# Will this change to a Trainium2 kernel pass its check?

The kernel runs 3 model parts in a row (starcoder3, gmlpb, pe) on the 8 cores of one Trainium2 chip. It is written with Tile and Bass and kept as a source tree under src/, which a build step joins into one file. The check builds it, runs it in the instruction-level simulator with the race detector on, and compares the outputs with a reference. The source before the change passes.

## The change

~~~diff
--- a/src/common/fold.py
+++ b/src/common/fold.py
@@ -1,23 +1,36 @@
-def fold(s, got, p, arrived, ring, extra=()):
-    pe, n, ident = s.pe, got.shape[2], s.c["ident"]
+from src.common.kit import ALU
+MIDDLE = 64
+def build(s):
+    pool, comb = s.pool, s.comb
+    mark = pool.mark(pool.e.memset(comb, 0.0))
+    t = comb[:, MIDDLE : MIDDLE + 16]
+    for r in range(8):
+        pool.wait(mark)
+        mark = pool.mark(pool.e.affine_select(out=t, in_=t, compare_op=ALU.not_equal, fill=1.0, base=-16 * r, pattern=[[-1, 16]], channel_multiplier=1))
+    s.m["comb"] = mark
+def window(s, i, rows):
+    return s.comb[:, MIDDLE - 16 * i : MIDDLE - 16 * i + rows]
+def fold(s, got, tiles, rows, arrived, ring, residual, ready):
+    pe, n = s.pe, got.shape[2]
     b, ps = ring.take(pe)
-    for lhsT, rhs, ready in extra:
-        pe.wait(ready)
-        pe.e.matmul(ps[:p, :n], lhsT=lhsT, rhs=rhs, start=lhsT is extra[0][0], stop=False)
+    o = ps[:rows, :n]
+    pe.wait(ready, s.m["comb"])
+    pe.e.matmul(o, lhsT=s.c["ident"][:rows, :rows], rhs=residual, start=True, stop=False)
     pe.wait(arrived)
-    for r in range(8):
-        last = pe.e.matmul(ps[:p, :n], lhsT=ident[:p, :p], rhs=got[:p, r], start=not extra and r == 0, stop=r == 7)
-    return b, ps[:p, :n], pe.mark(last)
-def fold_halves(s, got, p, n, arrived, ring, bias):
-    pe, ident = s.pe, s.c["ident"]
+    for i in tiles:
+        last = pe.e.matmul(o, lhsT=window(s, i, rows), rhs=got[:, i], start=False, stop=i == tiles[-1])
+    return b, o, pe.mark(last)
+def fold_halves(s, got, tiles, n, arrived, ring, bias):
+    pe, rows = s.pe, 16 * len(tiles)
     ones, row, ready = bias
     b, ps = ring.take(pe)
     pe.wait(ready)
     for h in range(2):
-        pe.e.matmul(ps[64 * h : 64 * h + p, :n], lhsT=ones, rhs=row[:, h * n : (h + 1) * n], start=True, stop=False)
+        pe.e.matmul(ps[64 * h : 64 * h + rows, :n], lhsT=ones[:, :rows], rhs=row[:, h * n : (h + 1) * n], start=True, stop=False)
     pe.wait(*arrived)
-    for r in range(8):
+    for i in tiles:
         for h in range(2):
-            last = pe.e.matmul(ps[64 * h : 64 * h + p, :n], lhsT=ident[:p, :p], rhs=got[:p, r, h * n : (h + 1) * n], start=False, stop=r == 7)
+            o = ps[64 * h : 64 * h + rows, :n]
+            last = pe.e.matmul(o, lhsT=window(s, i, rows), rhs=got[:, i, h * n : (h + 1) * n], start=False, stop=i == tiles[-1])
     return b, ps, pe.mark(last)
 
--- a/src/gmlp/order.py
+++ b/src/gmlp/order.py
@@ -9,7 +9,7 @@
         enter.norm_in(s, b, x, ready)
         fill(s, 2)
         if b == 0:
-            down.own(s, 0, 64, 80, s.down_ring, s.act)
+            down.own(s, 0, range(4, 5), s.down_ring, s.act)
         enter.turn(s, b, ring)
         enter.project(s, b, big)
         if b == 0:
--- a/src/pe/mlp.py
+++ b/src/pe/mlp.py
@@ -1,7 +1,7 @@
 from src.common.fold import fold_halves
 from src.common.kit import ALU, ACT
 from src.pe.config import N, T, D, TILES
-def up(s, ring, between):
+def up(s, ring):
     pe, act, dve, blocks = s.pe, s.act, s.dve, []
     for m in range(4):
         b, ps = ring.take(pe)
@@ -9,8 +9,6 @@
         for k in range(8):
             last = pe.e.matmul(ps[:, :T], lhsT=s.ew["w_up"][:, k, m * 128 : (m + 1) * 128], rhs=s.eh2[:, k], start=k == 0, stop=k == 7)
         blocks.append((b, ps[:, :T], pe.mark(last)))
-        if m == 1:
-            between()
     rstd, shift = s.espread[:, 0], s.espread[:, 1]
     dve.wait(*s.m["spread"], s.m["egw"])
     for m, (b, ps, done) in enumerate(blocks):
@@ -39,11 +37,11 @@
             mark = clock.mark(clock.e.copy(out, ps) if clock is s.act else clock.e.tensor_copy(out, ps))
             ring.give(b, mark)
             marks.append(mark)
-        s.m["egot", j] = s.exchange.scatter(f"edn{j}", s.egot[:48, :, j * 512 : (j + 1) * 512], s.epart[:, :, j * 512 : (j + 1) * 512], "R (S p) i f -> S (i p) R f", marks)
+        s.m["egot", j] = s.exchange.scatter(f"edn{j}", s.egot[:, :, j * 512 : (j + 1) * 512], s.epart[:, :, j * 512 : (j + 1) * 512], "R (S p) i f -> S (R p) i f", marks)
 def own(s, ring):
     dve, marks = s.dve, []
     bias = (s.c["ones"][96:97, :48], s.rows_c[96:97, :], s.m["ebd"])
-    b, ps, mark = fold_halves(s, s.egot[:48], 48, 512, [s.m["egot", 0], s.m["egot", 1]], ring, bias)
+    b, ps, mark = fold_halves(s, s.egot, range(TILES), 512, [s.m["egot", 0], s.m["egot", 1]], ring, bias)
     dve.wait(mark, s.m["els_m"], s.m["ex2s"], *s.m["down_over"])
     out = s.all2[:, :].rearrange("(i s p) f -> s i p f", s=8, p=16)
     for j in range(2):
--- a/src/pe/order.py
+++ b/src/pe/order.py
@@ -10,7 +10,7 @@
     enter.own_columns(s, s.pid["pool"])
     plan.store_y1(s)
     enter.normalise(s, [B(i) for i in (1, 2, 3, 4)])
-    for j in (1, 2, 3):
+    for j in (1, 2, 3, 4):
         down.send(s, j, after=s.m["all1", 0])
     big, small = B(1, 2), B(3, 4)
     sr, tr, mr = B(6, 7), B(3, 4), B(5)
@@ -19,7 +19,6 @@
     v = qkv.block(s, "w_v", big)
     qkv.evacuate(s, "w_q", q, big, small)
     qkv.evacuate(s, "w_v", v, big, small)
-    down.send(s, 4)
     for u in range(9):
         if u < 6:
             attend.scores(s, u, sr)
@@ -34,22 +33,24 @@
     attend.send(s)
     fill(s, 99)
     s.m["down_over"] = [(s.pe, s.pe.n)]
-    for j in (1, 2):
-        down.own(s, j, 0, 80, B(0, 5), s.act)
-    down.send_rows(s, 1)
+    own = lambda j: down.own(s, j, range(5), B(0), s.act)
+    own(1)
+    out.weight_sums(s, B(4))
     for t in range(3):
         out.tile(s, t, B(1, 2))
     out.send_stats(s)
     out.send_x2(s, B(3))
-    for j in (3, 4):
-        down.own(s, j, 0, 80, B(0, 5), s.act)
+    down.send(s, 5)
+    own(2)
+    down.send_rows(s, 1)
+    own(3)
+    out.statistics(s, [B(6), B(7)])
+    mlp.up(s, B(1, 2, 3, 4))
+    out.send_residual(s)
+    own(4)
     down.send_rows(s, 2)
-    down.send(s, 5, after=s.m["eh2"])
-    out.weight_sums(s, B(4))
-    mlp.up(s, B(1, 2, 3, 4), lambda: out.statistics(s, [B(6), B(7)]))
-    out.send_residual(s)
     mlp.down(s, B(4, 5, 6, 7))
-    down.own(s, 5, 0, 80, B(0), s.act)
+    own(5)
     down.send_rows(s, 3)
     mlp.own(s, B(1, 2))
 
--- a/src/pe/plan.py
+++ b/src/pe/plan.py
@@ -20,7 +20,7 @@
     s.ehid = a.take("ehid", [128, 4, T])
     s.ehn = Ring([a.take(f"ehn{i}", [128, 128]) for i in range(2)])
     s.ejunk = region(s, "F", 24 * 1024 + 1792).take("ejunk", [128, 128])
-    s.epart, s.egot, s.y2 = b.take("epart", [128, TILES, D]), b.take("egot", [128, 8, D]), b.take("y2", [48, D])
+    s.epart, s.egot, s.y2 = b.take("epart", [128, TILES, D]), b.take("egot", [128, TILES, D]), b.take("y2", [48, D])
     s.elm = region(s, "E", 28672).take("elm", [48, D])
     s.ebo = region(s, "F", 24 * 1024 + 1536).take("ebo", [1, 128])
     s.all2 = s.nc.dram_tensor("all2", [T, D], s.y2.dtype)
--- a/src/schedule.py
+++ b/src/schedule.py
@@ -31,9 +31,10 @@
     consts.place(s, g)
     vectors.place(s, g)
     s.cos, s.sin = g.take("cos", [128, 640]), g.take("sin", [128, 640])
+    s.comb = g.take("comb", [128, 144])
     s.eps, s.bq_scaled = g.take("eps", [128, 1], F32), g.take("bq_scaled", [128, 3], F32)
     s.ga, s.ba = g.take("ga", [128, 24]), g.take("ba", [128, 24])
-    early = s.early = region(s, "A")
+    early = s.early = region(s, "B", 28 * 1024)
     s.wide = [early.take(f"wide{i}", [128, 5, 128]) for i in range(2)]
     s.raw_tables = [early.take(n + "_raw", [128, 5, 64]) for n in ("cos", "sin")]
     first.place(s)
--- a/src/star/down.py
+++ b/src/star/down.py
@@ -10,10 +10,9 @@
     one = e.take("part1", [128, TILES, 1024])
     s.bd80 = region(s, "E").take("bd80", [80, D])
     s.part = [region(s, "E", 10240).take("part0", [128, TILES, 512]), one, e.take("part2", [128, TILES, 1536])]
-    s.got = [region(s, "G", s.xown_byte).take("got0", [80, 8, 512])]
-    s.got += [region(s, "D", 8192 * j).take(f"got{j + 1}", [80, 8, 512]) for j in range(3)]
-    s.got += [region(s, "E").take("got4", [80, 8, 512])]
-    s.got += [region(s, "B", 24576).take("got5", [80, 8, 512])]
+    s.got = [region(s, "G", s.xown_byte).take("got0", [128, TILES, 512])]
+    d = region(s, "D")
+    s.got += [d.take(f"got{j}", [128, TILES, 512]) for j in range(1, 6)]
     s.y0 = region(s, "C").take("y0", [80, D])
     s.all0 = [s.nc.dram_tensor(f"all0_{r}", [640, 512 * n], s.y0.dtype) for r, (_, n) in enumerate(ROWS)]
 def load(s, after):
@@ -48,19 +47,17 @@
     at = slice(512 * (j - first), 512 * (j - first) + 512)
     marks = [m for (jj, t), m in s.m["partial", g].items() if jj == j and t0 <= t < t0 + n]
     if (j, t0) == (0, 0):
-        marks.append(s.exchange.signal("free0", [s.m["residual_sent"], *s.m["h_read"]]))
-    if j == 4:
-        marks.append(s.exchange.signal("free4", s.m["part_sent", 1]))
-    out = s.got[j][16 * t0 : 16 * (t0 + n)]
-    mark = s.exchange.scatter(f"dn{j}_{t0}", out, s.part[g][:, t0 : t0 + n, at], "R (S p) i f -> S (i p) R f", [*marks, after])
+        marks.append(s.exchange.signal("free", [s.m["residual_sent"], *s.m["h_read"]]))
+    tiles = slice(t0, t0 + n)
+    mark = s.exchange.scatter(f"dn{j}_{t0}", s.got[j][:, tiles], s.part[g][:, tiles, at], "R (S p) i f -> S (R p) i f", [*marks, after])
     s.m.setdefault(("got", j), []).append(mark)
     s.m.setdefault(("part_sent", g), []).append(s.exchange.read)
-def own(s, j, first, last, ring, clock):
-    js = slice(j * 512, (j + 1) * 512)
-    res = (s.c["ident"][:last, :last], s.x2s.rearrange("p R f -> p (R f)")[:last, js], s.m["x2b"])
-    b, ps, mark = fold(s, s.got[j], last, s.m["got", j], ring, [res])
+def own(s, j, tiles, ring, clock):
+    js, first, rows = slice(j * 512, (j + 1) * 512), 16 * tiles[0], 16 * (tiles[-1] + 1)
+    res = s.x2s.rearrange("p R f -> p (R f)")[:rows, js]
+    b, ps, mark = fold(s, s.got[j], tiles, rows, s.m["got", j], ring, res, s.m["x2b"])
     clock.wait(mark)
-    out, src = s.y0[first:last, js], ps[first:last]
+    out, src = s.y0[first:rows, js], ps[first:]
     done = clock.mark(clock.e.copy(out, src) if clock is s.act else clock.e.tensor_copy(out, src))
     ring.give(b, done)
     s.m["folded", j] = mark
--- a/src/star/order.py
+++ b/src/star/order.py
@@ -1,4 +1,4 @@
-from src.common import consts, rope, vectors
+from src.common import consts, fold, rope, vectors
 from src.common.clock import Count
 from src.common.kit import ACT
 from src.gmlp import plan as gplan
@@ -14,6 +14,7 @@
     s.act.e.activation(s.ln_small[:, 0, 43:44], s.eps, ACT.Sqrt)
     vectors.load(s)
     consts.build(s)
+    fold.build(s)
     s.turn_ring = B(5, 6, 7)
     first.stats(s, 0)
     first.sums_on_act(s, 2)
@@ -45,7 +46,7 @@
         if k == 16:
             s.m["tables"] = rope.tables(s, s.raw_tables, s.m["tables_raw"], 5, 64, True, s.wide, s.turn_ring, (s.cos, s.sin))
     out.load(s, s.pid["sp"])
-    up.load(s, 0, 12, [*s.m["tables"], (s.dve, s.m["xn", 4][1])])
+    up.load(s, 0, 12, [])
     s.m["rows_gone"] = [(s.dve, s.dve.n), (s.pe, s.pe.n)]
     first.gain(s, 1, 4)
     qkv.send_kv(s, 0, *accs[3], B(3))
@@ -136,7 +137,7 @@
     fill(s, 1)
     down.send(s, 0, 4, 1)
     fill(s, 2)
-    down.own(s, 0, 0, 64, s.down_ring, s.act)
+    down.own(s, 0, range(4), s.down_ring, s.act)
 def fill(s, n):
     for _ in range(n):
         j, t = next(s.bulk, (None, None))
~~~

## Review

The change moves got4 and got5 to region D, the early block to region B, and adds comb. Where in src/ are the regions defined?

~~~text
$ grep -rnE 'region\(s, |def region|regions' src
src/pe/plan.py:7:    f, a, c, b = region(s, "F"), region(s, "A"), region(s, "C", 6144), region(s, "B")
src/pe/plan.py:22:    s.ejunk = region(s, "F", 24 * 1024 + 1792).take("ejunk", [128, 128])
src/pe/plan.py:24:    s.elm = region(s, "E", 28672).take("elm", [48, D])
src/pe/plan.py:25:    s.ebo = region(s, "F", 24 * 1024 + 1536).take("ebo", [1, 128])
src/pe/plan.py:28:    g = region(s, "G", 2304, 4864)
src/pe/plan.py:31:    q = region(s, "G", s.xown_byte, s.xown_byte + 4096)
src/pe/plan.py:32:    r = region(s, "G", s.xown_byte + 8192, s.q_byte)
src/pe/plan.py:33:    s.ewide = [r.take("ewide0", [128, TILES, 128]), region(s, "A", 30592).take("ewide1", [128, TILES, 128])]
src/pe/plan.py:36:    s.etmp = Ring([region(s, "A", 3072 * i).take(f"etmp{i}", [128, 2, T], F32) for i in range(2)])
src/pe/plan.py:37:    s.espread = region(s, "A", 17408).take("espread", [128, 2, T], F32)
src/pe/plan.py:39:    s.ehilo, s.erows = q.take("ehilo", [128, TILES, 2, 2]), region(s, "A", 14336).take("erows", [2, 2, T])
src/schedule.py:30:    g = s.g = region(s, "G")
src/schedule.py:36:    early = s.early = region(s, "A")
src/common/plan.py:12:def region(s, span, first=0, last=None):
src/gmlp/plan.py:5:    f, c, a = region(s, "F"), region(s, "C", 6144), region(s, "A")
src/gmlp/plan.py:8:    d = region(s, "D")
src/gmlp/plan.py:10:    old = region(s, "G", s.xown_byte)
src/gmlp/plan.py:19:    s.rows_a, s.rows_c = d.take("rows_a", [128, 1024]), region(s, "D", 28672).take("rows_c", [128, 1024])
src/gmlp/plan.py:20:    s.y1 = region(s, "D", 27648).take("y1", [64, 512])
src/star/down.py:8:    s.wd = region(s, "B").take("wd", [128, 6, D])
src/star/down.py:9:    e = region(s, "E")
src/star/down.py:11:    s.bd80 = region(s, "E").take("bd80", [80, D])
src/star/down.py:12:    s.part = [region(s, "E", 10240).take("part0", [128, TILES, 512]), one, e.take("part2", [128, TILES, 1536])]
src/star/down.py:13:    s.got = [region(s, "G", s.xown_byte).take("got0", [80, 8, 512])]
src/star/down.py:14:    s.got += [region(s, "D", 8192 * j).take(f"got{j + 1}", [80, 8, 512]) for j in range(3)]
src/star/down.py:15:    s.got += [region(s, "E").take("got4", [80, 8, 512])]
src/star/down.py:16:    s.got += [region(s, "B", 24576).take("got5", [80, 8, 512])]
src/star/down.py:17:    s.y0 = region(s, "C").take("y0", [80, D])
src/star/first.py:7:    f, b, d = region(s, "F"), region(s, "B"), region(s, "D")
src/star/first.py:12:    s.ln_junk = region(s, "D", 18432).take("ln_junk", [128, D])
src/star/norm2.py:9:    t = region(s, "G", 2304, 2304 + 2560)
src/star/norm2.py:15:    s.h2 = region(s, "D").take("h2", [128, TILES, 8, 3, 128])
src/star/up.py:6:    s.wu = region(s, "A").take("wu", [128, 24, 768])
src/star/up.py:7:    q = region(s, "G", s.q_byte)
src/star/attend.py:7:    f = region(s, "F")
src/star/attend.py:11:    e = region(s, "E")
src/star/qkv.py:14:    s.x2s = region(s, "G", at).take("x2s", [80, 8, 384])
src/star/qkv.py:15:    c = region(s, "B", 18432)
src/star/out.py:6:    c, g = region(s, "C"), s.g
src/star/out.py:11:    tail = region(s, "F", 24 * 1024)
~~~

After the change, src/schedule.py puts early at B+28 KB and hands it on to first.place. What else does src/star/first.py place in early, B and D?

~~~text
$ cat -n src/star/first.py | sed -n '1,80p'
1	from src.common.banks import half
2	from src.common.clock import Ring
3	from src.common.kit import BF, F32, ALU, ACT
4	from src.common.plan import region
5	from src.star.config import N, TILES, D
6	def place(s):
7	    f, b, d = region(s, "F"), region(s, "B"), region(s, "D")
8	    s.x = Ring([f.take(f"xin{i}", [128, D]) for i in range(4)])
9	    s.wq = b.take("wq", [128, 24, 384])
10	    s.wk, s.wv = s.early.take("wk", [128, 24, 32]), s.early.take("wv", [128, 24, 32])
11	    s.hT = (d.take("hTa", [128, 24, 384]), d.take("hTb", [128, 24, 256]))
12	    s.ln_junk = region(s, "D", 18432).take("ln_junk", [128, D])
13	    s.ln_small = s.early.take("ln_small", [128, TILES, 44], F32)
14	def load_first(s):
15	    s.m["x"], s.m["wq"] = {}, []
16	    for t in range(3):
17	        _load_x(s, t)
18	    by_partition = lambda n: s.ins[N + n].rearrange("(p k) n -> p k n", p=128)
19	    s.m["wkv"] = [s.stream.load(t, by_partition(n)) for t, n in ((s.wk, "w_k"), (s.wv, "w_v"))]
20	    _load_wq(s, 0)
21	def load_rest(s):
22	    _load_x(s, 3)
23	    _load_wq(s, 1)
24	    _load_x(s, 4)
25	    _load_wq(s, 2)
26	    _load_wq(s, 3)
27	def _load_wq(s, g):
28	    k = slice(6 * g, 6 * g + 6)
29	    s.m["wq"] += [s.stream.load(s.wq[:, k], s.ins[N + "w_q"].rearrange("(p k) n -> p k n", p=128)[:, k])] * 6
30	def _load_x(s, t):
31	    i, slot, free = s.x.open()
32	    cuts = (0, D // 2, D) if t == 0 else (0, D)
33	    src = s.ins[N + "x"][t * 128 : (t + 1) * 128, :]
34	    s.m["x"][t] = (i, slot, [s.stream.load(slot[:, a:b], src[:, a:b], free) for a, b in zip(cuts, cuts[1:])])
35	def stats(s, t):
36	    dve, act, (_, x, loaded), sm = s.dve, s.act, s.m["x"][t], s.ln_small[:, t]
37	    for k in range(6):
38	        dve.wait(loaded[-1] if k > 2 else loaded[0])
39	        last = dve.e.bn_stats(sm[:, 6 * k : 6 * k + 6], x[:, k * 512 : (k + 1) * 512])
40	    dve.wait(dve.mark(last))
41	    mv = dve.mark(dve.e.bn_aggr(sm[:, 36:38], sm[:, 0:36].rearrange("p (a b) -> p a b", b=6)))
42	    act.wait(mv, s.m["eps"])
43	    s.m["ln_sd", t] = act.mark(act.e.activation(sm[:, 38:39], sm[:, 37:38], ACT.Sqrt, bias=s.eps, scale=1.0))
44	def sums_on_act(s, t):
45	    act, (_, x, loaded), sm = s.act, s.m["x"][t], s.ln_small[:, t]
46	    act.wait(*loaded)
47	    act.wait(act.mark(act.e.activation(s.ln_junk, x, ACT.Copy, accum_out=sm[:, 40:41])))
48	    s.m["ln_sums"] = act.mark(act.e.activation(s.ln_junk, x, ACT.Square, accum_out=sm[:, 41:42]))
49	def stats_from_sums(s, t):
50	    dve, act, sm = s.dve, s.act, s.ln_small[:, t]
51	    dve.wait(s.m["ln_sums"])
52	    dve.wait(dve.mark(dve.e.tensor_scalar(sm[:, 36:38], sm[:, 40:42], 1.0 / D, None, ALU.mult)))
53	    minus_var = dve.mark(dve.e.scalar_tensor_tensor(sm[:, 42:43], sm[:, 36:37], sm[:, 36:37], sm[:, 37:38], ALU.mult, ALU.subtract))
54	    act.wait(minus_var)
55	    s.m["ln_sd", t] = act.mark(act.e.activation(sm[:, 38:39], sm[:, 42:43], ACT.Sqrt, bias=s.eps, scale=-1.0))
56	def normalise(s, t):
57	    dve, (i, x, _), sm = s.dve, s.m["x"][t], s.ln_small[:, t]
58	    dve.wait(s.m["ln_sd", t])
59	    dve.wait(dve.mark(dve.e.reciprocal(sm[:, 39:40], sm[:, 38:39])))
60	    for piece in range(3):
61	        c = x[:, piece * 1024 : (piece + 1) * 1024]
62	        s.m["xn", t] = dve.mark(dve.e.tensor_scalar(c, c, sm[:, 36:37], sm[:, 39:40], ALU.subtract, ALU.mult))
63	def turn(s, t):
64	    i, x, _ = s.m["x"][t]
65	    for piece in range(3):
66	        last = _turn(s, t, piece, x.rearrange("p (q k) -> p k q", k=24), s.m["xn", t])
67	    s.x.give(i, last)
68	def _turn(s, t, piece, x, ready):
69	    b, ps = s.turn_ring.take(s.pe)
70	    s.pe.wait(ready, s.m["ident"])
71	    for k in range(8):
72	        last = s.pe.e.transpose(half(ps)[:, k * 128 : (k + 1) * 128], x[:, piece * 8 + k], s.c["ident"])
73	    done = s.pe.mark(last)
74	    p, c = (0, t) if t < 3 else (1, t - 3)
75	    out = s.hT[p][:, piece * 8 : piece * 8 + 8, c * 128 : (c + 1) * 128]
76	    clock = s.dve if piece == 2 and t in (1, 2) else s.act
77	    clock.wait(done, s.m["ln_sums"])
78	    src = half(ps).rearrange("p (k t) -> p k t", k=8)
79	    copied = clock.mark(clock.e.copy(out, src) if clock is s.act else clock.e.tensor_copy(out, src))
80	    s.turn_ring.give(b, copied)
~~~

first.py gives early wk, wv and ln_small after wide and the raw tables: 2560+1280+3072+896 = 7808 bytes (880 rounded up to 896), so B+28672 to B+36480. wq ends at B+18432. What does src/star/qkv.py place from B+18432, and when are wk and wv read?

~~~text
$ cat -n src/star/qkv.py | sed -n '1,80p'
1	from src.common import rope
2	from src.common.banks import half
3	from src.common.clock import Ring
4	from src.common.kit import F32, ALU, ACT
5	from src.common.plan import region
6	from src.common.vectors import col
7	from src.star.config import N, SCALE, T, PASSES
8	def place(s):
9	    g = s.g
10	    s.q, s.k, s.vT, s.v = (g.take(n, sh) for n, sh in (("q", [128, 3, T]), ("k", [128, T]), ("vT", [128, T]), ("v", [128, 5, 128])))
11	    at = g.at_ - g.first
12	    s.rope_s = Ring([g.take(f"rope_s{i}", [128, 384]) for i in range(4)])
13	    s.rope_a, s.rope_b = (Ring([g.take(f"rope_{n}{i}", [128, 384]) for i in range(2)]) for n in "ab")
14	    s.x2s = region(s, "G", at).take("x2s", [80, 8, 384])
15	    c = region(s, "B", 18432)
16	    s.wkv_own = c.take("wkv_own", [128, 24, 64])
17	    s.kv_own = [c.take(f"kv_own{p}", [128, n // 2]) for p, (_, n) in enumerate(PASSES)]
18	    s.kv_all = [c.take(f"kv_all{p}", [128, 2, 2, n // 2]) for p, (_, n) in enumerate(PASSES)]
19	def own_weights(s):
20	    s.dve.wait(*s.m["wkv"])
21	    for i, w in enumerate((s.wk, s.wv)):
22	        s.m["wkv_own"] = s.dve.mark(s.dve.e.tensor_copy(s.wkv_own[:, :, 32 * i : 32 * i + 32], w))
23	def _kv(s, p, k, ps):
24	    n = PASSES[p][1] // 2
25	    w = s.wkv_own[:, k]
26	    for h in range(2):
27	        last = s.pe.e.matmul(ps[64 * h : 64 * h + 64, :n], lhsT=w, rhs=s.hT[p][:, k, h * n : (h + 1) * n], start=k == 0, stop=k == 23)
28	    return last
29	def chunk(s, p, k, accs):
30	    pe = s.pe
31	    pe.wait(s.m["h", p][k], s.m["wkv_own"], s.m["wq"][k])
32	    n = PASSES[p][1]
33	    last = _kv(s, p, k, accs[3][1])
34	    if k == 23:
35	        s.m["kv", p] = pe.mark(last)
36	    for j in range(3):
37	        last = pe.e.matmul(accs[j][1][:, :n], lhsT=s.wq[:, k, j * 128 : (j + 1) * 128], rhs=s.hT[p][:, k], start=k == 0, stop=k == 23)
38	        if k == 23:
39	            s.m["acc", p, j] = pe.mark(last)
40	def block(s, p, j, ring):
41	    pe = s.pe
42	    n = PASSES[p][1]
43	    i, ps = ring.take(pe)
44	    for k in range(24):
45	        pe.wait(s.m["h", p][k])
46	        if j is None:
47	            last = _kv(s, p, k, ps)
48	        else:
49	            last = pe.e.matmul(ps[:, :n], lhsT=s.wq[:, k, j * 128 : (j + 1) * 128], rhs=s.hT[p][:, k], start=k == 0, stop=k == 23)
50	        if j is not None and k % 8 == 7 and k < 23:
51	            yield
52	    s.m[("kv", p) if j is None else ("acc", p, j)] = pe.mark(last)
53	    yield i, ps
54	def send_kv(s, p, i, ps, ring):
55	    n = PASSES[p][1] // 2
56	    s.dve.wait(s.m["kv", p])
57	    mark = s.dve.mark(s.dve.e.tensor_copy(s.kv_own[p], ps[:, :n]))
58	    ring.give(i, mark)
59	    def parts_of(rank):
60	        to = slice(32 * (rank % 4), 32 * (rank % 4) + 32)
61	        return [(s.kv_all[p][to, v, h], s.kv_own[p][64 * h + 32 * v : 64 * h + 32 * v + 32, :]) for v in range(2) for h in range(2)]
62	    s.m["kv_all", p] = s.exchange.to_group(f"kv{p}", parts_of, [mark])
63	    s.m["kv_read", p] = s.exchange.read
64	def receive_kv(s, p):
65	    act, (t0, n) = s.act, PASSES[p]
66	    act.wait(s.m["kv_all", p], s.m["vec"])
67	    whole = s.kv_all[p].rearrange("p v h t -> p v (h t)")
68	    slot, k = s.rope_s.take(act)
69	    mark = act.mark(act.e.activation(k[:, :n], whole[:, 0], ACT.Identity, bias=col(s, N + "b_k"), scale=1.0))
70	    s.m["raw_qk", p, None] = (slot, k, mark)
71	    s.m["vT", p] = act.mark(act.e.activation(s.vT[:, t0 : t0 + n], whole[:, 1], ACT.Identity, bias=col(s, N + "b_v"), scale=1.0))
72	def evacuate(s, p, j, i, ps, ring):
73	    n, act = PASSES[p][1], s.act
74	    act.wait(s.m["acc", p, j], s.m["vec"])
75	    slot, q = s.rope_s.take(act)
76	    mark = act.mark(act.e.activation(q[:, :n], ps[:, :n], ACT.Identity, bias=s.bq_scaled[:, j : j + 1], scale=SCALE))
77	    ring.give(i, mark)
78	    s.m["raw_qk", p, j] = (slot, q, mark)
79	def rotate(s, p, j, ring):
80	    slot, q, mark = s.m["raw_qk", p, j]
~~~

The qkv tiles in B are 3072, 384, 256, 1536 and 1024 bytes from 18432 if PASSES is 384 and 256, ending at 24704, below early's 28672. wk and wv are read by DVE at line 22. wd covers B in src/star/down.py, so what does its load wait for?

~~~text
$ cat -n src/star/down.py | sed -n '1,80p'
1	from src.common.fold import fold
2	from src.common.kit import ALU, rows
3	from src.common.plan import region
4	from src.star.config import N, CHUNKS, TILES, D
5	GROUPS = ((0, 1), (1, 2), (3, 3))
6	ROWS = ((0, 1), (1, 2), (3, 2), (5, 1))
7	def place(s):
8	    s.wd = region(s, "B").take("wd", [128, 6, D])
9	    e = region(s, "E")
10	    one = e.take("part1", [128, TILES, 1024])
11	    s.bd80 = region(s, "E").take("bd80", [80, D])
12	    s.part = [region(s, "E", 10240).take("part0", [128, TILES, 512]), one, e.take("part2", [128, TILES, 1536])]
13	    s.got = [region(s, "G", s.xown_byte).take("got0", [80, 8, 512])]
14	    s.got += [region(s, "D", 8192 * j).take(f"got{j + 1}", [80, 8, 512]) for j in range(3)]
15	    s.got += [region(s, "E").take("got4", [80, 8, 512])]
16	    s.got += [region(s, "B", 24576).take("got5", [80, 8, 512])]
17	    s.y0 = region(s, "C").take("y0", [80, D])
18	    s.all0 = [s.nc.dram_tensor(f"all0_{r}", [640, 512 * n], s.y0.dtype) for r, (_, n) in enumerate(ROWS)]
19	def load(s, after):
20	    s.m["bd80"] = s.stream.load(s.bd80, s.ins[N + "b_down"].partition_broadcast(80), after)
21	    s.m["wd"] = s.stream.slices(s.wd, rows(s.ins[N + "w_down"]), 1)
22	def send_residual(s):
23	    s.m["x2s"] = s.exchange.scatter("x2", s.x2s, s.x2, "R (S p) i f -> S (i p) R f", [s.m["x2", t] for t in range(TILES)])
24	    s.m["residual_sent"] = s.exchange.read
25	def add_bias(s):
26	    x = s.x2s.rearrange("p R f -> p (R f)")
27	    s.dve.wait(s.m["x2s"], s.m["bd80"])
28	    s.m["x2b"] = s.dve.mark(s.dve.e.tensor_tensor(x, x, s.bd80, ALU.add))
29	def partial(s, j, t, ring, clock):
30	    pe = s.pe
31	    g = next(i for i, (f, n) in enumerate(GROUPS) if f <= j < f + n)
32	    at = 512 * (j - GROUPS[g][0])
33	    c = next(i for i, (f, n) in enumerate(CHUNKS) if f <= t < f + n)
34	    b, ps = ring.take(pe)
35	    pe.wait(s.m["hid", c])
36	    for k in range(6):
37	        pe.wait(s.m["wd"][k])
38	        last = pe.e.matmul(ps, lhsT=s.hid[:, k, t * 128 : (t + 1) * 128], rhs=s.wd[:, k, j * 512 : (j + 1) * 512], start=k == 0, stop=k == 5)
39	    done = pe.mark(last)
40	    over = (s.m["mixall_read"], s.m.get("x2b"), s.m["part_sent", 0] if g == 2 else None)
41	    clock.wait(done, *over)
42	    out = s.part[g][:, t, at : at + 512]
43	    mark = clock.mark(clock.e.copy(out, ps) if clock is s.act else clock.e.tensor_copy(out, ps))
44	    ring.give(b, mark)
45	    s.m.setdefault(("partial", g), {})[j, t] = mark
46	def send(s, j, t0=0, n=TILES, after=None):
47	    g, first = next((i, f) for i, (f, w) in enumerate(GROUPS) if f <= j < f + w)
48	    at = slice(512 * (j - first), 512 * (j - first) + 512)
49	    marks = [m for (jj, t), m in s.m["partial", g].items() if jj == j and t0 <= t < t0 + n]
50	    if (j, t0) == (0, 0):
51	        marks.append(s.exchange.signal("free0", [s.m["residual_sent"], *s.m["h_read"]]))
52	    if j == 4:
53	        marks.append(s.exchange.signal("free4", s.m["part_sent", 1]))
54	    out = s.got[j][16 * t0 : 16 * (t0 + n)]
55	    mark = s.exchange.scatter(f"dn{j}_{t0}", out, s.part[g][:, t0 : t0 + n, at], "R (S p) i f -> S (i p) R f", [*marks, after])
56	    s.m.setdefault(("got", j), []).append(mark)
57	    s.m.setdefault(("part_sent", g), []).append(s.exchange.read)
58	def own(s, j, first, last, ring, clock):
59	    js = slice(j * 512, (j + 1) * 512)
60	    res = (s.c["ident"][:last, :last], s.x2s.rearrange("p R f -> p (R f)")[:last, js], s.m["x2b"])
61	    b, ps, mark = fold(s, s.got[j], last, s.m["got", j], ring, [res])
62	    clock.wait(mark)
63	    out, src = s.y0[first:last, js], ps[first:last]
64	    done = clock.mark(clock.e.copy(out, src) if clock is s.act else clock.e.tensor_copy(out, src))
65	    ring.give(b, done)
66	    s.m["folded", j] = mark
67	    s.m["y0", j] = [*s.m.get(("y0", j), []), done]
68	def send_rows(s, r):
69	    f, w = ROWS[r]
70	    out = s.all0[r][:, :].rearrange("(i s p) f -> s i p f", s=8, p=16)
71	    ready = [s.m["y0", j] for j in range(f, f + w)]
72	    s.m["all0", r] = s.exchange.to_root(f"y0_{r}", lambda rank: out[rank], s.y0[:, f * 512 : (f + w) * 512], ready)
~~~

down.py puts wd over all of B; the after argument goes to the load of bd80 at line 20, and wd is loaded behind it through the same stream at line 21. With the change got1 to got5 become 5 tiles of 5120 bytes, D+0 to D+25600. Where in src/ are scatter and signal defined, and which lines call signal?

~~~text
$ grep -rnE 'class Exchange|def (scatter|signal|to_group|to_root|_[a-z]+)|\.signal\(|exchange\.(scatter|to_group|to_root|gather|all)|Exchange\(' src
src/pe/mlp.py:42:        s.m["egot", j] = s.exchange.scatter(f"edn{j}", s.egot[:48, :, j * 512 : (j + 1) * 512], s.epart[:, :, j * 512 : (j + 1) * 512], "R (S p) i f -> S (i p) R f", marks)
src/pe/mlp.py:55:    s.m["all2"] = s.exchange.to_root("y2", lambda rank: out[rank], s.y2, marks)
src/pe/attend.py:34:    s.m["emixall"] = s.exchange.gather("emix", s.emixall, s.emix, "R p t -> S p R t", [s.m["emix", h] for h in (0, 1)])
src/pe/out.py:25:    s.m["est"] = s.exchange.gather("est", s.egot_st, s.est, "R p i t -> S p R i t", [s.m["ex2", t] for t in range(TILES)])
src/pe/out.py:27:    s.m["ex2s"] = s.exchange.scatter("ex2", s.ex2s, s.ex2, "R (S p) i f -> S (i p) R f", [s.m["ex2", t] for t in range(TILES)])
src/pe/out.py:39:    s.m["eh2"] = s.exchange.gather("eh", s.eh2, s.ehown, "R p t -> S p R t", [mark])
src/common/state.py:17:        self.exchange = Exchange(tc, self.pool)
src/common/exchange.py:6:class Exchange:
src/common/exchange.py:11:    def _lane(self):
src/common/exchange.py:16:    def _send(self, name, out, in_, after, sizes, **form):
src/common/exchange.py:24:    def signal(self, name, after=()):
src/common/exchange.py:33:    def scatter(self, name, out, in_, pattern, after=(), **sizes):
src/common/exchange.py:35:    def to_root(self, name, out_of, in_, after=()):
src/common/exchange.py:37:    def to_group(self, name, parts_of, after=()):
src/common/exchange.py:41:    def _direct(self, name, sends_of, most, total, after):
src/gmlp/gate.py:30:    s.m["gate"] = s.exchange.scatter(f"gate{b}", s.gate, s.mixed, "R (S p) i f -> S (i p) R f", marks)
src/gmlp/gate.py:64:        s.m["all1", first] = s.exchange.gather(f"y1_{first}", out, in_, "R (i p) f -> S (R p) i f", [ready], p=16)
src/gmlp/plan.py:27:def _rows(s, out, b):
src/gmlp/enter.py:58:    s.m["sv"] = s.exchange.scatter(f"sv{b}", s.sv, v, "R (i p) (S f) -> S (R p) i f", [done], p=16)
src/star/down.py:23:    s.m["x2s"] = s.exchange.scatter("x2", s.x2s, s.x2, "R (S p) i f -> S (i p) R f", [s.m["x2", t] for t in range(TILES)])
src/star/down.py:51:        marks.append(s.exchange.signal("free0", [s.m["residual_sent"], *s.m["h_read"]]))
src/star/down.py:53:        marks.append(s.exchange.signal("free4", s.m["part_sent", 1]))
src/star/down.py:55:    mark = s.exchange.scatter(f"dn{j}_{t0}", out, s.part[g][:, t0 : t0 + n, at], "R (S p) i f -> S (i p) R f", [*marks, after])
src/star/down.py:72:    s.m["all0", r] = s.exchange.to_root(f"y0_{r}", lambda rank: out[rank], s.y0[:, f * 512 : (f + w) * 512], ready)
src/star/first.py:27:def _load_wq(s, g):
src/star/first.py:30:def _load_x(s, t):
src/star/first.py:68:def _turn(s, t, piece, x, ready):
src/star/norm2.py:17:    s.m["stats", t] = s.exchange.gather(f"st{t}", s.norm_got[t], s.norm_st[:, t], "R p t -> S p R t", [s.m["x2", t]])
src/star/norm2.py:37:    s.m["h2", t] = s.exchange.gather(f"h{t}", s.h2[:, t], s.hown[t], "R p h t -> S p R h t", [mark])
src/star/order.py:76:def _small_loads(s):
src/star/order.py:82:def _units(s):
src/star/attend.py:59:    s.m["mixall", t] = s.exchange.gather(f"mix{t}", s.mixall[t], s.mix[t], "R p h t -> S p R h t", [s.m["mix", t]])
src/star/qkv.py:23:def _kv(s, p, k, ps):
src/star/qkv.py:62:    s.m["kv_all", p] = s.exchange.to_group(f"kv{p}", parts_of, [mark])
~~~

The signal calls in src/ are down.py lines 51 and 53; the change drops the second. The new scatter pattern puts R ahead of p in the output partition; gmlp/enter.py line 58 and gate.py line 64 already use (R p). got4 and got5 now lie in D. What does src/gmlp/plan.py place in D?

~~~text
$ cat -n src/gmlp/plan.py | sed -n '1,45p'
1	from src.common.kit import BF, F32, rows
2	from src.common.plan import region
3	from src.gmlp.config import N
4	def place(s):
5	    f, c, a = region(s, "F"), region(s, "C", 6144), region(s, "A")
6	    s.win = [f.take("win0", [128, 4, 3072]), a.take("win1", [128, 4, 3072])]
7	    s.wout = [c.take("wout0", [128, 12, 512]), a.take("wout1", [128, 12, 512])]
8	    d = region(s, "D")
9	    s.wpos_raw = d.take("wpos_raw", [128, 4, 512])
10	    old = region(s, "G", s.xown_byte)
11	    s.posT = [old.take(f"posT{b}", [128, 4, 512]) for b in (0, 1)]
12	    s.gX = d.take("gX", [64, 512], F32)
13	    s.gxn, s.ghT = d.take("gxn", [64, 512]), d.take("ghT", [128, 4, 64])
14	    s.uv = d.take("uv", [128, 1536])
15	    s.sv, s.mixed = d.take("sv", [128, 4, 192]), d.take("mixed", [128, 4, 192])
16	    s.gate, s.gpT = d.take("gate", [64, 8, 192]), d.take("gpT", [128, 12, 64])
17	    s.gs = [d.take(f"gs{b}", [128, 192]) for b in (0, 1)]
18	    s.bs = [d.take(f"bs{b}", [128, 192]) for b in (0, 1)]
19	    s.rows_a, s.rows_c = d.take("rows_a", [128, 1024]), region(s, "D", 28672).take("rows_c", [128, 1024])
20	    s.y1 = region(s, "D", 27648).take("y1", [64, 512])
21	    s.gsm, s.gtmp = d.take("gsm", [128, 48], F32), d.take("gtmp", [64, 512], F32)
22	    s.bin_rows, s.bout_rows = [s.rows_a, s.rows_c], [s.rows_a[96:97, :512], s.rows_a[96:97, 512:]]
23	def load_first(s, after):
24	    st, ins = s.stream, s.ins
25	    s.m["win", 0] = st.slices(s.win[0], rows(ins[N + "w_in0"]), 1, after)
26	    s.m["wout", 0] = st.slices(s.wout[0], rows(ins[N + "w_out0"]), 6)
27	def _rows(s, out, b):
28	    return [s.stream.load(out[32 * i : 32 * i + 1, :], b[i * 1024 : (i + 1) * 1024].unsqueeze(0)) for i in range(3)]
29	def load_second(s, up_over, quiet):
30	    st, ins = s.stream, s.ins
31	    s.sp.wait(*up_over)
32	    s.m["bin", 0] = _rows(s, s.rows_a, ins[N + "b_in0"])
33	    s.sp.wait(*quiet)
34	    s.m["wpos", 0] = st.load(s.wpos_raw, rows(ins[N + "w_pos0"]))
35	    s.m["bout"] = [st.load(s.bout_rows[b], ins[N + f"b_out{b}"].unsqueeze(0)) for b in (0, 1)]
36	    s.m["gsbs"] = []
37	    for b in (0, 1):
38	        s.m["gsbs"] += [st.load(s.gs[b], ins[N + f"g_s{b}"].partition_broadcast(128)), st.load(s.bs[b], ins[N + f"b_s{b}"].partition_broadcast(128))]
39	    load_win1(s, (0, 1), None)
40	def load_win1(s, ks, after):
41	    s.sp.wait(after)
42	    w = rows(s.ins[N + "w_in1"])
43	    for k in ks:
44	        s.m.setdefault(("win", 1), []).append(s.stream.load(s.win[1][:, k : k + 1], w[:, k : k + 1]))
45	def load_rest1(s):
~~~

With the printed sizes, rows_a starts at D+19968 and ends at 22016, y1 is at 27648 and rows_c at 28672, outside got5's end of 25600. got1 to got5 now also fill partitions 80 to 127. In src/gmlp/gate.py, what does the all1 gather wait for?

~~~text
$ cat -n src/gmlp/gate.py | sed -n '1,75p'
1	from src.common.banks import half
2	from src.common.kit import ALU, ACT
3	from src.common.vectors import col
4	from src.gmlp.config import N, P
5	def mix(s, b, ring):
6	    dve, pe, act = s.dve, s.pe, s.act
7	    full = [128, 4, 192]
8	    dve.wait(s.m["sv"], *s.m["gsbs"])
9	    dve.wait(dve.mark(dve.e.tensor_tensor(s.sv, s.sv, s.gs[b].unsqueeze(1).to_broadcast(full), ALU.mult)))
10	    ready = dve.mark(dve.e.tensor_tensor(s.sv, s.sv, s.bs[b].unsqueeze(1).to_broadcast(full), ALU.add))
11	    pe.wait(ready, *s.m["posT", b])
12	    marks = []
13	    for two in range(2):
14	        i, ps = ring.take(pe)
15	        for p in (2 * two, 2 * two + 1):
16	            o = ps[:, 192 * (p % 2) : 192 * (p % 2) + 192]
17	            for r in range(4):
18	                last = pe.e.matmul(o, lhsT=s.posT[b][:, r, p * 128 : (p + 1) * 128], rhs=s.sv[:, r], start=r == 0, stop=r == 3)
19	        done = pe.mark(last)
20	        clock = dve if two else act
21	        clock.wait(done, *s.m.get("mixed_free", []))
22	        for p in (2 * two, 2 * two + 1):
23	            o, bias = ps[:, 192 * (p % 2) : 192 * (p % 2) + 192], col(s, N + f"b_pos{b}", p)
24	            if clock is act:
25	                mark = act.mark(act.e.activation(s.mixed[:, p], o, ACT.Identity, bias=bias, scale=1.0))
26	            else:
27	                mark = dve.mark(dve.e.tensor_scalar(s.mixed[:, p], o, bias, None, ALU.add))
28	        ring.give(i, mark)
29	        marks.append(mark)
30	    s.m["gate"] = s.exchange.scatter(f"gate{b}", s.gate, s.mixed, "R (S p) i f -> S (i p) R f", marks)
31	    s.m["mixed_free"] = [s.exchange.read]
32	def leave(s, b, ring, x, out):
33	    dve, pe, act = s.dve, s.pe, s.act
34	    u, gate, thirds = s.uv[:P, :], s.gate.rearrange("p R f -> p (R f)"), []
35	    dve.wait(s.m["gate"], s.m["gelu"])
36	    for j in range(3):
37	        c = slice(512 * j, 512 * j + 512)
38	        mark = dve.mark(dve.e.tensor_tensor(u[:, c], u[:, c], gate[:, c], ALU.mult))
39	        i, ps = ring.take(pe)
40	        pe.wait(mark)
41	        for k in range(4):
42	            last = pe.e.transpose(half(ps)[:, k * 64 : (k + 1) * 64], u[:, (4 * j + k) * 128 : (4 * j + k + 1) * 128], s.c["ident"][:P, :P])
43	        done = pe.mark(last)
44	        act.wait(done)
45	        thirds.append(act.mark(act.e.copy(s.gpT[:, 4 * j : 4 * j + 4], half(ps)[:, :256].rearrange("p (k t) -> p k t", k=4))))
46	        ring.give(i, thirds[-1])
47	    s.m["uv_free"] = [done, s.m["v_sent"]]
48	    i, ps = ring.take(pe)
49	    pe.wait(s.m["wout", b], s.m["bout"])
50	    pe.e.matmul(ps[:P, :], lhsT=s.c["ones"][96:97, :P], rhs=s.bout_rows[b], start=True, stop=False)
51	    for k in range(12):
52	        pe.wait(thirds[k // 4])
53	        o = ps[64 * (k % 2) : 64 * (k % 2) + 64, :]
54	        last = pe.e.matmul(o, lhsT=s.gpT[:, k], rhs=s.wout[b][:, k], start=k == 1, stop=k >= 10)
55	    done = pe.mark(last)
56	    dve.wait(done)
57	    dve.wait(dve.mark(dve.e.tensor_tensor(s.gtmp, ps[:P, :], x, ALU.add)))
58	    mark = dve.mark(dve.e.tensor_tensor(out, s.gtmp, ps[P:, :], ALU.add))
59	    ring.give(i, mark)
60	    return mark
61	def send(s, ready):
62	    for first, n in ((0, 3), (3, 1)):
63	        out, in_ = s.all1[:, first : first + n], s.y1[16 * first : 16 * (first + n)]
64	        s.m["all1", first] = s.exchange.gather(f"y1_{first}", out, in_, "R (i p) f -> S (R p) i f", [ready], p=16)
~~~

Which order does src/gmlp/order.py give to own, the posT turns and the blocks?

~~~text
$ cat -n src/gmlp/order.py | sed -n '1,60p'
1	from src.gmlp import enter, gate, plan, pos
2	from src.pe import plan as eplan
3	from src.star import down
4	from src.star.order import fill
5	def run(s):
6	    ring, big = s.banks.ring(1, 2), s.banks.ring(3, 4)
7	    x, ready = s.y0[:64, :512], list(s.m["y0", 0])
8	    for b in (0, 1):
9	        enter.norm_in(s, b, x, ready)
10	        fill(s, 2)
11	        if b == 0:
12	            down.own(s, 0, 64, 80, s.down_ring, s.act)
13	        enter.turn(s, b, ring)
14	        enter.project(s, b, big)
15	        if b == 0:
16	            win0_over = (s.pe, s.pe.n)
17	        pos.turn(s, b, ring, s.act)
18	        enter.send_side(s, b)
19	        if b == 0:
20	            plan.load_win1(s, (2,), s.m["sv"])
21	        else:
22	            eplan.load(s, ("w_o",), s.m["sv"])
23	        fill(s, 4)
24	        gate.mix(s, b, big)
25	        if b == 0:
26	            plan.load_win1(s, (3,), s.m["gate"])
27	            plan.load_rest1(s)
28	        fill(s, 3 if b else 2)
29	        out = (s.gX, s.y1)[b]
30	        ready = [gate.leave(s, b, ring, x, out)]
31	        if b == 0:
32	            down.send_rows(s, 0)
33	            s.sp.wait(win0_over, (s.pe, s.pe.n))
34	            eplan.load(s, ("w_k", "w_q"), None)
35	        x = out
36	    eplan.load(s, ("w_v",), s.m["gate"])
37	    gate.send(s, ready[0])
38	    eplan.load(s, ("w_up", "w_down"), s.m["all1", 0])
39	    eplan.load_scale(s, s.els, "ls_a", None)
40	    eplan.load_scale(s, s.elm, "ls_m", None)
41	    s.m["block1_over"] = [(s.pe, s.pe.n), (s.dve, s.dve.n), (s.act, s.act.n)]
~~~

all1 for first 0 is gathered after y1's last DVE add, which follows block 1's gtmp, gpT, rows_a and uv reads, so its arrival frees those D tiles. gmlp/order.py fills 2+4+2 and 2+4+3, that is 17. Where does pe/order.py fill before the sends, given that send 4 moves up?

~~~text
$ cat -n src/pe/order.py | sed -n '1,60p'
1	from src.common import consts
2	from src.pe import attend, enter, mlp, out, plan, qkv
3	from src.star import down
4	from src.star.order import fill
5	def run(s):
6	    B = s.banks.ring
7	    consts.build_late(s)
8	    qkv.tables(s, B(1, 2))
9	    fill(s, 3)
10	    enter.own_columns(s, s.pid["pool"])
11	    plan.store_y1(s)
12	    enter.normalise(s, [B(i) for i in (1, 2, 3, 4)])
13	    for j in (1, 2, 3):
14	        down.send(s, j, after=s.m["all1", 0])
15	    big, small = B(1, 2), B(3, 4)
16	    sr, tr, mr = B(6, 7), B(3, 4), B(5)
17	    k, q = qkv.block(s, "w_k", big), qkv.block(s, "w_q", big)
18	    qkv.evacuate(s, "w_k", k, big, small)
19	    v = qkv.block(s, "w_v", big)
20	    qkv.evacuate(s, "w_q", q, big, small)
21	    qkv.evacuate(s, "w_v", v, big, small)
22	    down.send(s, 4)
23	    for u in range(9):
24	        if u < 6:
25	            attend.scores(s, u, sr)
26	            attend.soften(s, u, sr)
27	        if u == 1:
28	            qkv.turn_v(s, small)
29	            fill(s, 1)
30	        if u in (5, 8):
31	            attend.product(s, (u - 5) // 3, mr)
32	        if 2 <= u < 8:
33	            attend.turn(s, u - 2, tr)
34	    attend.send(s)
35	    fill(s, 99)
36	    s.m["down_over"] = [(s.pe, s.pe.n)]
37	    for j in (1, 2):
38	        down.own(s, j, 0, 80, B(0, 5), s.act)
39	    down.send_rows(s, 1)
40	    for t in range(3):
41	        out.tile(s, t, B(1, 2))
42	    out.send_stats(s)
43	    out.send_x2(s, B(3))
44	    for j in (3, 4):
45	        down.own(s, j, 0, 80, B(0, 5), s.act)
46	    down.send_rows(s, 2)
47	    down.send(s, 5, after=s.m["eh2"])
48	    out.weight_sums(s, B(4))
49	    mlp.up(s, B(1, 2, 3, 4), lambda: out.statistics(s, [B(6), B(7)]))
50	    out.send_residual(s)
51	    mlp.down(s, B(4, 5, 6, 7))
52	    down.own(s, 5, 0, 80, B(0), s.act)
53	    down.send_rows(s, 3)
54	    mlp.own(s, B(1, 2))
~~~

The calls to fill and the contents of bulk decide whether partials of j=4 exist before send 4. The second half of src/star/order.py holds back, bulk and fill. Which sends and fills stand there, and what is bulk's order of (j, t)?

~~~text
$ cat -n src/star/order.py | sed -n '80,150p'
80	    for t, n in zip(s.raw_tables, ("cos", "sin")):
81	        s.m["tables_raw"] = raw.add(s.act.e.dma_start(out=t, in_=s.ins[N + n].rearrange("(p t) w -> p t w", p=128)), 16)
82	def _units(s):
83	    for u in range(18):
84	        if u < 15:
85	            attend.scores(s, u, s.score_ring)
86	            attend.soften(s, u, s.score_ring)
87	        if u >= 3 and u % 3 == 2:
88	            attend.product(s, (u - 5) // 3 + 0, s.mix_ring)
89	            attend.send(s, (u - 5) // 3)
90	        if 2 <= u < 17:
91	            attend.turn(s, u - 2, s.flip_ring)
92	        yield
93	def back(s):
94	    B = s.banks.ring
95	    wo = B(0, 1)
96	    for _ in range(5):
97	        next(s.attention)
98	    for t in range(5):
99	        for third, _ in enumerate(out.tile(s, t, wo)):
100	            next(s.attention, None)
101	            if t in (2, 3) and third == 0:
102	                norm2.turn(s, t - 2, s.flip_ring)
103	        norm2.send_stats(s, t)
104	        if t:
105	            norm2.normalise(s, t - 1)
106	    s.m["mixall_read"] = [(s.pe, s.pe.n)]
107	    attention_over = [(s.pe, s.pe.n), (s.dve, s.dve.n), (s.act, s.act.n), (s.pool, s.pool.n), *s.m["mix_read"]]
108	    ring = B(2, 3, 4)
109	    up.block(s, 0, 0, ring)
110	    norm2.turn(s, 2, s.flip_ring)
111	    norm2.normalise(s, 4)
112	    up.block(s, 0, 1, ring)
113	    norm2.turn(s, 3, s.flip_ring)
114	    up.block(s, 0, 2, ring)
115	    norm2.turn(s, 4, s.flip_ring)
116	    down.send_residual(s)
117	    for m in range(3, 6):
118	        up.block(s, 0, m, ring)
119	    down.load(s, [s.m["h2", 4], *s.m["mixall_read"], *(s.m["acc", 1, j] for j in range(3)), s.m["vT", 1], s.m["kv_read", 1]])
120	    gplan.load_first(s, attention_over)
121	    down.add_bias(s)
122	    s.down_ring = B(5, 6, 7, 0)
123	    for m in range(6):
124	        up.block(s, 1, m, ring)
125	        if m == 4:
126	            for t in range(2):
127	                down.partial(s, 0, t, s.down_ring, (s.dve, s.act)[t % 2])
128	            down.send(s, 0, 0, 2)
129	    up_over = [(s.pe, s.pe.n), (s.act, s.act.n)]
130	    for t in (2, 3):
131	        down.partial(s, 0, t, s.down_ring, (s.dve, s.act)[t % 2])
132	    down.send(s, 0, 2, 2)
133	    gplan.load_second(s, up_over, s.m["got", 0])
134	    eplan.load_early(s, up_over)
135	    s.bulk = iter([(0, 4)] + [(j, t) for j in range(1, 6) for t in range(5)])
136	    fill(s, 1)
137	    down.send(s, 0, 4, 1)
138	    fill(s, 2)
139	    down.own(s, 0, 0, 64, s.down_ring, s.act)
140	def fill(s, n):
141	    for _ in range(n):
142	        j, t = next(s.bulk, (None, None))
143	        if j is None:
144	            return
145	        down.partial(s, j, t, s.down_ring, s.act)
~~~

bulk has 26 items and fills before pe's sends total 1+2 in back, 17 in gmlp and 3 in pe, 23, so the 21 items through (4,4) exist before send 4. How do the constants in src/common/consts.py get built on Pool, and do their affine_select calls share the sign convention of comb?

~~~text
$ cat -n src/common/consts.py | sed -n '1,60p'
1	from src.common.kit import BF, F32, ALU
2	def fill(s, t, value, *cuts):
3	    pool = s.pool
4	    mark = pool.mark(pool.e.memset(t, value))
5	    for op, fill_, base, pattern, mult in cuts:
6	        pool.wait(mark)
7	        mark = pool.mark(pool.e.affine_select(out=t, in_=t, compare_op=op, fill=fill_, base=base, pattern=pattern, channel_multiplier=mult))
8	    return mark
9	def place(s, region):
10	    s.c = {n: region.take(n, [128, 128]) for n in ("ident", "ones", "diag", "edge", "rot_half", "rot_pair")}
11	def build(s):
12	    t = s.c
13	    eq, ge, gt = ALU.not_equal, ALU.is_ge, ALU.is_gt
14	    s.m["ident"] = fill(s, t["ident"], 0.0, (eq, 1.0, 0, [[-1, 128]], 1))
15	    s.m["ones"] = fill(s, t["ones"], 1.0)
16	    s.m["rot_half"] = fill(s, t["rot_half"], 0.0, (eq, -1.0, -64, [[-1, 128]], 1), (eq, 1.0, 64, [[-1, 128]], 1))
17	    s.m["diag"] = fill(s, t["diag"], 0.0, (ge, -1e30, 0, [[-1, 128]], 1))
18	    s.m["edge"] = fill(s, t["edge"], 0.0, (gt, -1e30, 0, [[1, 128]], -1))
19	def build_late(s):
20	    pool, t = s.pool, s.c["rot_pair"]
21	    two = t.rearrange("p (c two) -> p c two", two=2)
22	    mark = pool.mark(pool.e.memset(t, 0.0))
23	    for e, sign in ((0, -1.0), (1, 1.0)):
24	        pool.wait(mark)
25	        mark = pool.mark(pool.e.affine_select(out=two[:, :, e], in_=two[:, :, e], compare_op=ALU.not_equal, fill=sign, base=-1 if e == 0 else 0, pattern=[[-2, 64]], channel_multiplier=1))
26	    s.m["rot_pair"] = mark
~~~

The affine_select for ident (line 14 of consts.py) uses the same not_equal form with multiplier 1 and slope -1 as comb. wide and the raw tables moved to B under wd. Which engines write and read them in src/common/rope.py, and what marks does tables return?

~~~text
$ cat -n src/common/rope.py | sed -n '1,45p'
1	from src.common.banks import half
2	from src.common.kit import ALU
3	def tables(s, raws, loaded, tiles, width, twice, wides, ring, outs):
4	    dve, pe, act, marks = s.dve, s.pe, s.act, []
5	    dve.wait(loaded)
6	    for raw, w in zip(raws, wides):
7	        if twice:
8	            parts = [w[:, :, h * width : (h + 1) * width] for h in range(2)]
9	        else:
10	            v = w.rearrange("p t (h c two) -> p t h c two", h=2, two=2)
11	            parts = [v[:, :, h, :, e] for h in range(2) for e in range(2)]
12	        for part in parts:
13	            mark = dve.mark(dve.e.tensor_copy(part, raw))
14	        marks.append(mark)
15	    for w, out, mark in zip(wides, outs, list(marks)):
16	        b, ps = ring.take(pe)
17	        pe.wait(mark, s.m["ident"])
18	        for t in range(tiles):
19	            last = pe.e.transpose(half(ps)[:, t * 128 : (t + 1) * 128], w[:, t], s.c["ident"])
20	        act.wait(pe.mark(last))
21	        src = half(ps)[:, : tiles * 128].rearrange("f (t p) -> f t p", t=tiles)
22	        marks.append(act.mark(act.e.copy(out.rearrange("f (p t) -> f t p", t=tiles), src)))
23	        ring.give(b, marks[-1])
24	    return marks
25	def apply(s, rot, rot_ready, q, ready, cos, sin, tables, out, ring, temps):
26	    dve, pe, n = s.dve, s.pe, q.shape[1]
27	    b, ps = ring.take(pe)
28	    pe.wait(ready, rot_ready)
29	    turned = pe.mark(pe.e.matmul(ps[:, :n], lhsT=rot, rhs=q, start=True, stop=True))
30	    i, a = temps[0].take(dve)
31	    dve.wait(ready, *tables)
32	    m1 = dve.mark(dve.e.tensor_tensor(a[:, :n], q, cos, ALU.mult))
33	    j, c = temps[1].take(dve)
34	    dve.wait(turned)
35	    m2 = dve.mark(dve.e.tensor_tensor(c[:, :n], ps[:, :n], sin, ALU.mult))
36	    ring.give(b, m2)
37	    dve.wait(m1, m2)
38	    done = dve.mark(dve.e.tensor_tensor(out, a[:, :n], c[:, :n], ALU.add))
39	    temps[0].give(i, done)
40	    temps[1].give(j, done)
41	    return done
~~~

No hazard that was worked through fires; the checks in lib/ on the scatter pattern and the bodies of Stream and Clock were not read. Does the changed kernel pass the check?

## Verdict

1. The change gives got tiles partitions (R p) and sums R with comb. The window for tile i is nonzero at output rows 16i to 16i+15, so the sum equals the old one; comb's affine_select has the form of consts.py line 14.
2. early takes 7808 bytes at B+28672, past kv_all's likely end at 24704. wd's load waits for mixall_read and acc marks, which follow the PE and DVE reads of early.
3. got1 to got5 fill D+0 to D+25600, below y1 at 27648 and rows_c at 28672. Sends 1 to 4 come after all1 0, whose gather follows block 1's last DVE add. This weighs most, because rows_a on partition 96 is now overwritten; its read at gate.py line 50 comes before that add.
4. Send 4 needs 21 bulk items; 23 exist. free4 guarded got4 in E, which is no longer written.
5. Open but light: the checks in lib/ on the scatter pattern and the bodies of Stream and Clock were not read.

Forecast: passes.

## The check

~~~text
tile_stack_starcoder3_gmlpb_pe.py: 39 modules, 1719 lines
Relative error of output 0 in the simulator: 5.228e-03
Relative error of output 1 in the simulator: 7.730e-03
Relative error of output 2 in the simulator: 8.410e-03
1 passed
~~~

## What the pass rests on

The changed kernel passed with the three errors printed. The wait on all1 0 in pe/order.py line 14 guards D, where got1 to got4 now land. Does own_columns in src/pe/enter.py, which runs earlier, already make Pool wait for the same arrival?

~~~text
$ cat -n src/pe/enter.py | sed -n '1,40p'
1	from src.common import norm
2	from src.common.banks import half
3	from src.common.kit import ALU, ACT
4	from src.common.vectors import col
5	from src.pe.config import N, TILES
6	def own_columns(s, pid):
7	    from_ = s.all1[:, 0:TILES, s.ds((pid % 4) * 128, 128)]
8	    s.pool.wait(s.m["all1", 0], s.m["block1_over"])
9	    s.m["exown"] = s.pool.mark(s.pool.e.tensor_copy(s.exown, from_))
10	def normalise(s, rings):
11	    dve, pe, act = s.dve, s.pe, s.act
12	    dve.wait(s.m["all1", 0], s.m["block1_over"])
13	    for t in range(TILES):
14	        last = dve.e.bn_stats(s.eln[:, t, 0:6], s.all1[:, t])
15	    dve.wait(dve.mark(last))
16	    for t in range(TILES):
17	        last = dve.e.bn_aggr(s.eln[:, t, 6:8], s.eln[:, t, 0:6])
18	    norm.rsqrt(s, s.eln[:, :, 7], s.esmall[:, 0], s.esmall[:, 1], s.esmall[:, 2], [dve.mark(last)])
19	    banks = [r.take(pe) for r in rings]
20	    for t in range(TILES):
21	        slot, xn = s.exn.take(dve)
22	        mark = dve.mark(dve.e.tensor_scalar(xn, s.all1[:, t], s.eln[:, t, 6:7], s.esmall[:, 0, t : t + 1], ALU.subtract, ALU.mult))
23	        pe.wait(mark)
24	        for k in range(4):
25	            last = pe.e.transpose(half(banks[k][1])[:, t * 128 : (t + 1) * 128], xn[:, k * 128 : (k + 1) * 128], s.c["ident"])
26	        done = pe.mark(last)
27	        s.exn.give(slot, done)
28	    act.wait(s.m["block1_over"])
29	    s.m["ehT"] = [None] * 8
30	    for k in range(4):
31	        e = dve if k % 2 else act
32	        e.wait(done)
33	        for kk in (k, k + 4):
34	            out, src, g, b = s.ehT[:, kk], half(banks[k][1])[:, :384], col(s, N + "g_a", kk), col(s, N + "b_a", kk)
35	            ins = act.e.activation(out, src, ACT.Identity, bias=b, scale=g) if e is act else dve.e.tensor_scalar(out, src, g, b, ALU.mult, ALU.add)
36	            s.m["ehT"][kk] = e.mark(ins)
37	        rings[k].give(banks[k][0], s.m["ehT"][k + 4])
~~~

The order of fills and sends decides which partials exist when send 4 is emitted. What are the exact lines of the changed src/pe/order.py?

~~~text
$ cat -n src/pe/order.py | sed -n '1,40p'
1	from src.common import consts
2	from src.pe import attend, enter, mlp, out, plan, qkv
3	from src.star import down
4	from src.star.order import fill
5	def run(s):
6	    B = s.banks.ring
7	    consts.build_late(s)
8	    qkv.tables(s, B(1, 2))
9	    fill(s, 3)
10	    enter.own_columns(s, s.pid["pool"])
11	    plan.store_y1(s)
12	    enter.normalise(s, [B(i) for i in (1, 2, 3, 4)])
13	    for j in (1, 2, 3, 4):
14	        down.send(s, j, after=s.m["all1", 0])
15	    big, small = B(1, 2), B(3, 4)
16	    sr, tr, mr = B(6, 7), B(3, 4), B(5)
17	    k, q = qkv.block(s, "w_k", big), qkv.block(s, "w_q", big)
18	    qkv.evacuate(s, "w_k", k, big, small)
19	    v = qkv.block(s, "w_v", big)
20	    qkv.evacuate(s, "w_q", q, big, small)
21	    qkv.evacuate(s, "w_v", v, big, small)
22	    for u in range(9):
23	        if u < 6:
24	            attend.scores(s, u, sr)
25	            attend.soften(s, u, sr)
26	        if u == 1:
27	            qkv.turn_v(s, small)
28	            fill(s, 1)
29	        if u in (5, 8):
30	            attend.product(s, (u - 5) // 3, mr)
31	        if 2 <= u < 8:
32	            attend.turn(s, u - 2, tr)
33	    attend.send(s)
34	    fill(s, 99)
35	    s.m["down_over"] = [(s.pe, s.pe.n)]
36	    own = lambda j: down.own(s, j, range(5), B(0), s.act)
37	    own(1)
38	    out.weight_sums(s, B(4))
39	    for t in range(3):
40	        out.tile(s, t, B(1, 2))
~~~

Line 8 of src/pe/enter.py makes Pool wait for all1 0 before the sends, so the after in pe/order.py line 14 is a second copy of it. Both copies must go for the guard of D to vanish. Does the race detector then report remote writes into D?

got1 to got4 occupy D over block 1's tiles, on all 128 partitions. Pool sends them only after all1 0 has arrived, which shows that each core has finished its block 1. With own_columns moved behind the sends and after removed, Pool no longer waits for all1 0 before sends 1 to 4. Another core may still be reading gate, uv or gpT there, so the remote writes should be unordered with those accesses and the run should end in a data race.

~~~diff
--- a/src/pe/order.py
+++ b/src/pe/order.py
@@ -7,11 +7,11 @@
     consts.build_late(s)
     qkv.tables(s, B(1, 2))
     fill(s, 3)
-    enter.own_columns(s, s.pid["pool"])
     plan.store_y1(s)
     enter.normalise(s, [B(i) for i in (1, 2, 3, 4)])
     for j in (1, 2, 3, 4):
-        down.send(s, j, after=s.m["all1", 0])
+        down.send(s, j)
+    enter.own_columns(s, s.pid["pool"])
     big, small = B(1, 2), B(3, 4)
     sr, tr, mr = B(6, 7), B(3, 4), B(5)
     k, q = qkv.block(s, "w_k", big), qkv.block(s, "w_q", big)
~~~

The check should fail with a data race: the race detector likely names a RaceCondition between a remote write of got1 to got4 and an access to a block 1 tile in D.

~~~text
tile_stack_starcoder3_gmlpb_pe.py: 39 modules, 1719 lines
E   concourse.bass_interp.WorkerRaceCondition: Worker process crashed during simulation: 1 (exit code 1), 2 (exit code 1), 3 (exit code 1), 4 (exit code 1), 5 (exit code 1), 6 (exit code 1), 7 (exit code 1), 8 (exit code 1)
E   Worker 1 raised bass_rust.RaceCondition: Multi-core race on timed_kernel/got3_206: prior op issued by core 0, current op issued by core 0 (detected on core 0)
E   WRITE(timed_kernel/got3_206) without proper synchronization with prior op READ(timed_kernel/mixed_222) that updates sent2 to 80, but this WRITE only waited on sent2 >= 64. The prior op reads the source of core 0's remote-DMA group 56: 4 of 8 directions arrived; core 0 semaphore 150: arrival value 2, this WRITE is ordered after 16; core 7 semaphore 150: arrival value 8, this WRITE is ordered after 0; core 4 semaphore 150: arrival value 8, this WRITE is ordered after 0; core 3 semaphore 150: arrival value 8, this WRITE is ordered after 0 (semaphore values counted in increments since the start of the program).
E   Prior Instruction I-22021 :  PL RemoteDMABroadcastHostgenTriggerAnt wait:S[dve]>=268 out=[dt.bfloat16@timed_kernel/gate_223_set:[[1536, 64], [1, 1536]]] in=[dt.bfloat16@timed_kernel/mixed_222_set:[[768, 128], [1, 768]]] contiguous_bytes=384 remote_sem=150 remote_sem_name=x_gate1 local_sem_update=SyncUpdate(sync_type='semaphore', id=118, ant_name='sent2', update_mode='sem-add-imm', update_value=16, update_reg=None) src_stride_d=4194304 src_stride_i=262144 src_stride_j=384 dst_stride_s=384 dst_stride_i=262144 dst_stride_j=4194304 dim_i=16 dim_j=4 dst_shared=False cce=0 cce_dtype=0 replica_group_size=8 port_peer_only=False  layer=timed_kernel
E   Current Instruction I-22237 :  PL RemoteDMABroadcastHostgenTriggerAnt wait:S[sent1]>=320 out=[dt.bfloat16@timed_kernel/got3_206_set:[[2560, 128], [1, 2560]]] in=[dt.bfloat16@timed_kernel/part2_202_set:[[7680, 128], [1536, 5], [1, 512]]] contiguous_bytes=1024 remote_sem=155 remote_sem_name=x_dn3_0 local_sem_update=SyncUpdate(sync_type='semaphore', id=117, ant_name='sent1', update_mode='sem-add-imm', update_value=16, update_reg=None) src_stride_d=4194304 src_stride_i=262144 src_stride_j=3072 dst_stride_s=4194304 dst_stride_i=262144 dst_stride_j=1024 dim_i=16 dim_j=5 dst_shared=False cce=0 cce_dtype=0 replica_group_size=8 port_peer_only=False  layer=timed_kernel
E   Prior READ AP: PhysicalAccessPattern(ap=[[768, 1], [192, 4], [768, 16], [1, 192]], offset=0, dtype=dt.bfloat16, dynamic_ap_info=None, memref='timed_kernel/mixed_222', memsetref='timed_kernel/mixed_222_set', shape_register=None, bass_ap=None)
E   Current WRITE AP: PhysicalAccessPattern(ap=[[2560, 16], [512, 5], [1, 512]], offset=0, dtype=dt.bfloat16, dynamic_ap_info=None, memref='timed_kernel/got3_206', memsetref='timed_kernel/got3_206_set', shape_register=None, bass_ap=None)
E   Shadow view of prior READ:1660
E   Shadow view of current WRITE:1882
E   Prior Instruction Traceback:
E     File "test_sim_stack_starcoder3_gmlpb_pe.py", line 1161, in test_tile_stack_starcoder3_gmlpb_pe
E       _rtest()
E     File "test_sim_stack_starcoder3_gmlpb_pe.py", line 867, in test_tile_stack_starcoder3_gmlpb_pe
E       _ret = tile_stack_starcoder3_gmlpb_pe_kernel(tc, ins, outs)
E     File "src/main.py:17, in tile_stack_starcoder3_gmlpb_pe_kernel
E       schedule__run(tc, {k: whole(v) for k, v in ins.items()}, [whole(o) for o in outs])
E     File "src/schedule.py:24, in schedule__run
E       gmlp_order__run(s)
E     File "src/gmlp/order.py:24, in gmlp_order__run
E       gmlp_gate__mix(s, b, big)
E     File "src/gmlp/gate.py:30, in gmlp_gate__mix
E       s.m["gate"] = s.exchange.scatter(f"gate{b}", s.gate, s.mixed, "R (S p) i f -> S (i p) R f", marks)
E     File "src/common/exchange.py:34, in scatter
E       return self._send(name, out, in_, after, sizes, rearrange=pattern)
E     File "src/common/exchange.py:21, in _send
E       self.pool.e.remote_dma_broadcast_einops(out, in_, arrived.sem, lane.sem, sizes=sizes or None, **form, **barrier)
E     File "concourse/bass.py", line 830, in remote_dma_broadcast_einops
E   Current Instruction Traceback:
E     File "test_sim_stack_starcoder3_gmlpb_pe.py", line 1161, in test_tile_stack_starcoder3_gmlpb_pe
E       _rtest()
E     File "test_sim_stack_starcoder3_gmlpb_pe.py", line 867, in test_tile_stack_starcoder3_gmlpb_pe
E       _ret = tile_stack_starcoder3_gmlpb_pe_kernel(tc, ins, outs)
E     File "src/main.py:17, in tile_stack_starcoder3_gmlpb_pe_kernel
E       schedule__run(tc, {k: whole(v) for k, v in ins.items()}, [whole(o) for o in outs])
E     File "src/schedule.py:25, in schedule__run
E       pe_order__run(s)
E     File "src/pe/order.py:13, in pe_order__run
E       star_down__send(s, j)
E     File "src/star/down.py:52, in star_down__send
...
E     File "concourse/bass.py", line 830, in remote_dma_broadcast_einops
E   caused by RuntimeError: in instruction I-22237: OpDebugInfo(OpDebugInfoData { op_name: None, tensorizer_id: None, filename: Some("tile_stack_starcoder3_gmlpb_pe.py"), lineno: Some(145), bass_funcname: Some("common_exchange__Exchange._send"), kernel_name: Some("test_tile_stack_starcoder3_gmlpb_pe:timed_kernel"), 
E   (The other workers' errors are in this exception's `raised`, and on stderr.)
1 failed
~~~

## Why

In the version that passed, got3 takes D+10240 to D+15360 and overlaps mixed at D+12288 to D+13824. Pool waits for all1 0 and block1_over in src/pe/enter.py line 8 before it sends got1 to got4; after in src/pe/order.py line 14 names all1 0 too. With own_columns moved behind these sends and after dropped, worker 1 raised RaceCondition: the write of got3 was not ordered after core 0's gate1 scatter had read mixed. The all1 0 and block1_over waits left that place together, so the run does not separate them. Nor do the runs isolate comb, early's move to B or the dropped free4. In these runs, got sends into D over block 1's tiles held where Pool had waited for all1 0 first; without that wait, a race was reported at got3.

Read before the verdict: src/star/first.py:1-80, src/star/qkv.py:1-80, src/star/down.py:1-80, src/gmlp/plan.py:1-45, src/gmlp/gate.py:1-75, src/gmlp/order.py:1-60, src/pe/order.py:1-60, src/star/order.py:80-150, src/common/consts.py:1-60, src/common/rope.py:1-45.
